# Will this change to a Trainium2 kernel pass its check?

The kernel runs 3 model parts in a row (swinl, fnetl, tinyllama) on the 8 cores of one Trainium2 chip. It is written with Tile and Bass and kept as a source tree under src/, which a build step joins into one file. The check builds it, runs it in the instruction-level simulator with the race detector on, and compares the outputs with a reference. The source before the change passes.

## The change

~~~diff
--- a/src/common/gather.py
+++ b/src/common/gather.py
@@ -4,7 +4,7 @@
     phys = logical_to_physical_core_id(arm.logical - arm.logical % 8, arm.node_id_4)
     to = CoreAddress.from_physical(phys)
     return to.pnc, to.rid, get_dma_mask_from_physical(arm.pa.phys, phys)
-def to_rank0(k, name, pieces, own, *after):
+def to_rank0(k, name, pieces, *after):
     got, sent = k.tc.alloc_semaphore(f"{name}_got", fresh=True), k.tc.alloc_semaphore(f"{name}_sent")
     n, g = len(pieces(0)), k.nc.gpsimd
     chip = [ArmIdentity(i, n=512) for i in range(8)]
@@ -23,5 +23,4 @@
             g.sem_inc(sent, n * (16 - engines))
     k.at[name] = got, total
     k.sent.append((sent, 16 * n))
-    k.at[name + "_own"] = k.pool_side.load(own)
 
--- a/src/common/kernel.py
+++ b/src/common/kernel.py
@@ -9,16 +9,13 @@
         self.pe, self.act, self.dve = Lane(tc, nc.tensor, "pe"), Lane(tc, nc.scalar, "act"), Lane(tc, nc.vector, "dve")
         self.pool, self.sp = Lane(tc, nc.gpsimd, "pool"), Lane(tc, nc.sync, "sp")
         self.arena = Arena(nc)
-        self.t, self.dram, self.at, self.sent = {}, {}, {}, []
+        self.t, self.at, self.sent = {}, {}, []
         self.bank_free = {b: () for b in range(8)}
         self.stream, self.exchange = Stream(self), Exchange(self)
         self.act_side, self.pool_side, self.sp_side = Side(self, self.act, "aside"), Side(self, self.pool, "pside"), Side(self, self.sp, "sside")
     def put(self, plan):
         for name, zone, offset, shape, dtype in plan:
             self.t[name] = self.arena.put(name, zone, offset, shape, dtype)
-    def put_dram(self, plan):
-        for name, shape, dtype in plan:
-            self.dram[name] = self.nc.dram_tensor(name, list(shape), dtype)
     def take(self, *banks):
         for b in banks:
             self.pe.wait(*self.bank_free[b])
@@ -31,12 +28,12 @@
         self.pool.mark(self.nc.gpsimd.memset(self.t["tiny"][:, 2:3], 0.0))
         early = dict(early)
         for name in list(early):
-            for other in self.arena.aliases(name) if name in self.t else ():
+            for other in self.arena.aliases(name):
                 early.setdefault(other, early[name])
         rest = [self.arena.psum[:]] + [t[:] for n, t in self.t.items() if n not in early]
         for lane in (self.pe, self.act, self.dve, self.pool):
             done[lane.sem, lane.n] = list(rest)
         for name, marks in early.items():
             for sem, n in marks:
-                done.setdefault((sem, n), []).append(self.t[name][:] if name in self.t else self.dram[name][:, :])
+                done.setdefault((sem, n), []).append(self.t[name][:])
 
--- a/src/schedule.py
+++ b/src/schedule.py
@@ -18,7 +18,6 @@
 from src.tinyllama import plan as tiny_plan
 def run(tc, ins, outs):
     k = Kernel(tc, ins)
-    k.put_dram(swinl_plan.DRAM)
     for plan in (consts.PLAN, swinl_plan.PLAN, fnetl_plan.PLAN, tiny_plan.PLAN):
         k.put(plan)
     done = {}
@@ -180,6 +179,7 @@
     down.residual(k, (3,))
     down.first_half(k, (3,))
     down.second_half(k)
+    k.sp.wait(k.at["red3_3_sent"])
     tokens.begin_second(k, 0, 2, 2)
     tokens.add(k, "red2_", 0, 2, 2)
     tokens.second_statistics(k, 0, 2, 2)
--- a/src/stores.py
+++ b/src/stores.py
@@ -8,8 +8,10 @@
     return {name: [k.at[m] for m in marks] for name, marks in ARRIVALS.items()}
 def run(k, outs):
     t, (y0, y1, y2) = k.t, outs
+    rows = y0.rearrange("(g r b) c -> r g b c", r=8, b=16)
+    for r in range(8):
+        k.nc.sync.dma_start(out=rows[r], in_=t["y0g"][:, r, :], cond=k.rank == 0)
     k.nc.sync.dma_start(out=y1[256:, :], in_=t["z_rows"][:], cond=k.rank == 0)
-    k.nc.sync.dma_start(out=y0[:, :], in_=k.dram["y0g"][:, :768], cond=k.rank == 0)
     k.nc.sync.dma_start(out=y2.rearrange("t (n c) -> t n c", n=4), in_=t["y2g"][32:], cond=k.rank == 0)
     k.nc.sync.dma_start(out=y1[:256, :].rearrange("(a p) c -> p a c", p=128), in_=t["y1g"][:], cond=k.rank == 0)
 
--- a/src/swinl/mlp.py
+++ b/src/swinl/mlp.py
@@ -78,6 +78,8 @@
     k.at[f"y0c{n}"] = copy(k, k.act, t["y0"][64:128, 384 * n : 384 * n + 384], out[64:128, :])
     k.give([k.at[f"y0c{n}"]], bank)
 def send_rows(k):
-    rows = k.dram["y0g"][:, :768].rearrange("(g r b) c -> r g b c", r=8, b=16)
-    to_rank0(k, "y0g", lambda r: [(rows[r], k.t["y0"][:])], [(rows[0], k.t["y0"][:])], *(k.at[f"{name}{n}"] for name in ("y0_", "y0c") for n in range(2)))
+    marks = [k.at[f"{name}{n}"] for name in ("y0_", "y0c") for n in range(2)]
+    to_rank0(k, "y0g", lambda r: [(k.t["y0g"][:, r, :], k.t["y0"][:])], *marks)
+    k.dve.wait(*marks, k.at["red5_sent"])
+    k.at["y0g_own"] = copy(k, k.dve, k.t["y0g"][:, 0, :], k.t["y0"][:])
 
--- a/src/swinl/plan.py
+++ b/src/swinl/plan.py
@@ -1,5 +1,4 @@
 from src.common.types import BF16, F32
-DRAM = [("y0g", [1024, 784], BF16)]
 PLAN = [
     ("w_q", "w_in", 0, [128, 6, 384], BF16),
     ("w_k", "w_in", 4608, [128, 6, 384], BF16),
@@ -46,6 +45,7 @@
     ("red5", "w_in", 0, [128, 5, 768], BF16),
     ("hidd", "w_in", 7680, [128, 3, 3, 128], BF16),
     ("part5", "w_in", 9984, [128, 5, 768], BF16),
+    ("y0g", "w_in", 7680, [128, 8, 768], BF16),
     ("hide", "x2", 21856, [128, 3, 2, 128], BF16),
     ("x1c", "w_o", 0, [128, 768], BF16),
 ]
~~~

## Review

The change moves y0g from a DRAM tensor into SBUF zone w_in at offset 7680, replaces the own-row load with a DVE copy, and adds a sync wait on red3_3_sent. The first question is what src/swinl/plan.py places in w_in and at which offsets and shapes.

~~~text
$ cat -n src/swinl/plan.py | sed -n '1,60p'
1	from src.common.types import BF16, F32
2	DRAM = [("y0g", [1024, 784], BF16)]
3	PLAN = [
4	    ("w_q", "w_in", 0, [128, 6, 384], BF16),
5	    ("w_k", "w_in", 4608, [128, 6, 384], BF16),
6	    ("w_v", "w_in", 9216, [128, 6, 384], BF16),
7	    ("vtab", "w_in", 13824, [128, 3, 480], BF16),
8	    ("w_o", "w_o", 0, [128, 6, 768], BF16),
9	    ("w_up1", "w_mlp1", 0, [128, 6, 384], BF16),
10	    ("w_dn1", "w_mlp1", 4608, [128, 3, 768], BF16),
11	    ("colb", "const", 1152, [128, 48], BF16),
12	    ("rows", "const", 1248, [6, 128], BF16),
13	    ("cols", "const", 1504, [128, 60], F32),
14	    ("b_o", "const", 1760, [1, 768], BF16),
15	    ("b_dn1", "const", 3296, [1, 768], BF16),
16	    ("st1", "const", 4832, [128, 2, 12], F32),
17	    ("mv1", "const", 4928, [128, 2, 4], F32),
18	    ("mx", "const", 4960, [128, 6, 4], F32),
19	    ("rs", "const", 5056, [128, 3, 8], F32),
20	    ("st2", "const", 5152, [128, 12], F32),
21	    ("mv2", "const", 5216, [128, 4], F32),
22	    ("xw", "w_in", 16704, [128, 2, 768], BF16),
23	    ("p", "w_in", 19776, [128, 2, 4, 256], BF16),
24	    ("xn", "w_l3", 0, [128, 2, 768], BF16),
25	    ("hT", "w_l3", 3072, [128, 6, 256], BF16),
26	    ("qT", "w_l3", 6144, [128, 3, 256], BF16),
27	    ("kT", "w_l3", 7680, [128, 3, 256], BF16),
28	    ("v", "w_l3", 9216, [128, 2, 12, 33], BF16),
29	    ("pT", "w_l3", 25088, [128, 4, 8, 128], BF16),
30	    ("mix", "w_l3", 14912, [128, 3, 2, 128], BF16),
31	    ("mix_got", "w_l3", 17984, [128, 3, 2, 128], BF16),
32	    ("mixT", "w_l3", 19520, [128, 2, 3, 4, 32], BF16),
33	    ("x_own", "w_l3", 33280, [128, 768], BF16),
34	    ("x_got", "w_l3", 21056, [128, 768], BF16),
35	    ("b_v", "w_l3", 24128, [1, 384], BF16),
36	    ("x1", "x2", 0, [128, 768], F32),
37	    ("xn2", "x2", 3072, [128, 768], BF16),
38	    ("y0", "x2", 4608, [128, 768], BF16),
39	    ("h2c", "x2", 6144, [128, 6, 48], BF16),
40	    ("h2de", "x2", 6720, [128, 480], BF16),
41	    ("h2cg", "w_l3", 45056, [128, 8, 6, 48], BF16),
42	    ("hidc", "w_l3", 49664, [128, 3, 3, 128], BF16),
43	    ("partc", "w_l3", 51968, [128, 6, 384], BF16),
44	    ("redc", "w_l3", 56576, [128, 6, 384], BF16),
45	    ("h2deg", "w_in", 0, [128, 8, 480], BF16),
46	    ("red5", "w_in", 0, [128, 5, 768], BF16),
47	    ("hidd", "w_in", 7680, [128, 3, 3, 128], BF16),
48	    ("part5", "w_in", 9984, [128, 5, 768], BF16),
49	    ("hide", "x2", 21856, [128, 3, 2, 128], BF16),
50	    ("x1c", "w_o", 0, [128, 768], BF16),
51	]
~~~

y0g at 7680 would span 8*768*2=12288 bytes, to 19968, over w_k, w_v, vtab, hidd, part5, xw from 16704, and p from 19776. Hazards: late part5 or hidd reads, other zone tenants, remote arrival before those reads, blocked queues. Who writes and reads hidd, part5, red5 and y0 in src/swinl/mlp.py?

~~~text
$ cat -n src/swinl/mlp.py | sed -n '1,80p'
1	from src.common.gather import to_rank0
2	from src.common.lanes import copy
3	from src.common.types import ACT, OP
4	from src.swinl.config import BATCHES, HIDDEN_TILES
5	from src.swinl.ln_in import col
6	from src.swinl.ln_mid import normalized
7	def up(k, batch, banks):
8	    nc, t = k.nc, k.t
9	    lo, hi = BATCHES[batch]
10	    h, w = normalized(k, batch, True), t["w_up1"][:].rearrange("p k (c m) -> p k m c", m=HIDDEN_TILES)
11	    k.pe.wait(k.at["w_up1"], k.at["h2cg" if batch == "c" else "h2deg"])
12	    for m in range(HIDDEN_TILES):
13	        k.take(banks[m])
14	        out = k.arena.bank(banks[m])[:, : 128 * (hi - lo)]
15	        for kt in range(6):
16	            inst = nc.tensor.matmul(out, lhsT=w[:, kt, m, :], rhs=h[:, :, kt, :], start=kt == 0, stop=kt == 5)
17	        gelu(k, batch, m, out, k.pe.mark(inst), banks[m])
18	def gelu(k, batch, m, out, ready, bank):
19	    blocks = BATCHES[batch][1] - BATCHES[batch][0]
20	    k.act.wait(ready)
21	    dst = k.t["hid" + batch][:, m].rearrange("p a (r b) -> p r a b", b=16)
22	    src = out.rearrange("p (r a b) -> p r a b", a=blocks, b=16)
23	    k.at[f"hid{batch}{m}"] = k.act.mark(k.nc.scalar.activation(dst, src, ACT.Gelu_apprx_tanh, bias=col(k, "b_up", m)))
24	    k.give([k.at[f"hid{batch}{m}"]], bank)
25	def down(k, batch, i, n, bank, lane, *after):
26	    nc, t = k.nc, k.t
27	    g, c = BATCHES[batch][0] + i, slice(384 * n, 384 * n + 384)
28	    k.pe.wait(k.at["w_dn1"], *(k.at[f"hid{batch}{m}"] for m in range(HIDDEN_TILES)))
29	    k.take(bank)
30	    out = k.arena.bank(bank)[:, :384]
31	    for m in range(HIDDEN_TILES):
32	        inst = nc.tensor.matmul(out, lhsT=t["hid" + batch][:, m, i, :], rhs=t["w_dn1"][:, m, c], start=m == 0, stop=m == 2)
33	    lane.wait(k.pe.mark(inst), *after)
34	    done = copy(k, lane, t["part5"][:, g, c], out)
35	    k.give([done], bank)
36	    k.at.setdefault(f"part5_{g}", []).append(done)
37	def down_channels(k, banks):
38	    nc, t = k.nc, k.t
39	    k.pe.wait(k.at["w_dn1"], *(k.at[f"hidc{m}"] for m in range(HIDDEN_TILES)))
40	    done = []
41	    for j in range(6):
42	        b = banks[j % len(banks)]
43	        k.take(b)
44	        out = k.arena.bank(b)[:, :384]
45	        for m in range(HIDDEN_TILES):
46	            inst = nc.tensor.matmul(out, lhsT=t["w_dn1"][:, m, 128 * j : 128 * j + 128], rhs=t["hidc"][:, m].rearrange("p a r -> p (a r)"), start=m == 0, stop=m == 2)
47	        lane = (k.dve, k.act)[j % 2]
48	        lane.wait(k.pe.mark(inst))
49	        done.append(copy(k, lane, t["partc"][:, j, :], out))
50	        k.give(done[-1:], b)
51	        if j % 2:
52	            dst, src = (t[name][:, j - 1 : j + 1, :].rearrange("p k r -> p (k r)") for name in ("redc", "partc"))
53	            k.exchange.send(f"redc{j // 2}", dst, src, done[-2:], rearrange="R (S b) f -> S (R b) f")
54	def send_parts(k, *after):
55	    k.exchange.send("red5", k.t["red5"][:], k.t["part5"][:], *(k.at[f"part5_{g}"] for g in range(5)), *after, rearrange="R (S b) g c -> S (R b) g c")
56	def finish(k, b0, *after):
57	    nc, t = k.nc, k.t
58	    k.take(b0, b0 + 1)
59	    k.pe.wait(k.at["red5"], k.at["consts"])
60	    for n in range(2):
61	        c, out = slice(384 * n, 384 * n + 384), k.arena.bank(b0 + n)[:80, :384]
62	        for g in range(5):
63	            at = 128 - 16 * g
64	            inst = nc.tensor.matmul(out, lhsT=t["wsel"][:, at : at + 80], rhs=t["red5"][:, g, c], start=g == 0, stop=g == 4)
65	        k.dve.wait(k.pe.mark(inst), k.at["x1b"], *after)
66	        k.at[f"y0_{n}"] = k.dve.mark(nc.vector.tensor_tensor(out=t["y0"][:80, c], in0=out, in1=t["x1"][:80, c], op=OP.add))
67	        k.give([k.at[f"y0_{n}"]], b0 + n)
68	def critical_rows(k, n, bank):
69	    nc, t = k.nc, k.t
70	    k.take(bank)
71	    k.pe.wait(k.at["xrow"], k.at["consts"])
72	    out = k.arena.bank(bank)[:, :384]
73	    for a in range(3):
74	        at = 128 - 16 * (5 + a)
75	        x = t["xrow"][:, a].rearrange("b r (j c) -> b j r c", c=16)[:, 3 * n : 3 * n + 3]
76	        inst = nc.tensor.matmul(out, lhsT=t["wsel"][:16, at : at + 128], rhs=x, start=a == 0, stop=a == 2)
77	    k.act.wait(k.pe.mark(inst))
78	    k.at[f"y0c{n}"] = copy(k, k.act, t["y0"][64:128, 384 * n : 384 * n + 384], out[64:128, :])
79	    k.give([k.at[f"y0c{n}"]], bank)
80	def send_rows(k):
~~~

The layout lines showed y0g would share bytes with hidd, part5, xw and p. The question here is how to_rank0 in src/common/gather.py orders its sends, which semaphores it increments on rank 0, and what the own load did.

~~~text
$ cat -n src/common/gather.py | sed -n '1,30p'
1	from concourse.libnrt import ArmIdentity
2	from concourse.replica_groups import CoreAddress, get_dma_mask_from_physical, logical_to_physical_core_id
3	def route(arm):
4	    phys = logical_to_physical_core_id(arm.logical - arm.logical % 8, arm.node_id_4)
5	    to = CoreAddress.from_physical(phys)
6	    return to.pnc, to.rid, get_dma_mask_from_physical(arm.pa.phys, phys)
7	def to_rank0(k, name, pieces, own, *after):
8	    got, sent = k.tc.alloc_semaphore(f"{name}_got", fresh=True), k.tc.alloc_semaphore(f"{name}_sent")
9	    n, g = len(pieces(0)), k.nc.gpsimd
10	    chip = [ArmIdentity(i, n=512) for i in range(8)]
11	    total = n * sum(route(arm)[2].bit_count() for arm in chip if arm.logical % 8)
12	    k.pool.wait(*after)
13	    for arm in g.switch_core_id():
14	        rank = arm.logical % 8
15	        engines = 0
16	        if rank:
17	            pid, rid, mask = route(arm)
18	            engines = mask.bit_count()
19	            for dst, src in pieces(rank):
20	                g.remote_dma(dst, src, remote_sem=got, local_sem=sent, pid=pid, routing_id=rid, dma_engine_mask=mask)
21	            g.sem_inc(got, total)
22	        if engines < 16:
23	            g.sem_inc(sent, n * (16 - engines))
24	    k.at[name] = got, total
25	    k.sent.append((sent, 16 * n))
26	    k.at[name + "_own"] = k.pool_side.load(own)
~~~

Lines 7 to 26 of src/common/gather.py answer it: other ranks write rank 0 remotely after marks of their own y0. Lines 18 to 78 of src/swinl/mlp.py answered who uses part5, hidd and red5, and who writes y0: part5 is copied into by lanes and sent by the exchange. Open: rank r waits red5, yet rank 0's part5 pieces for other ranks may still be read when y0g lands. The question here is how the second half of src/schedule.py places send_rows and red5_sent waits.

~~~text
$ cat -n src/schedule.py | sed -n '93,172p'
93	    ln_mid.normalize(k)
94	    ln_mid.transposed(k)
95	    ln_mid.send(k, "h2c")
96	    ln_mid.to_channels(k)
97	    tables.transpose(k, (4, 5, 6))
98	    warm(k, 10, 7, hot(k, "w_v"))
99	    ln_mid.send(k, "h2de", k.at["h2cg"])
100	    k.stream.pieces(2, k.at["h2cg"], k.at["x1_1"], *(k.at[f"mix_got{m}_sent"] for m in range(3)))
101	    k.pe.wait(k.at["w_up1"])
102	    warm(k, 8, 7, hot(k))
103	    mlp.up(k, "c", (4, 5, 6))
104	    mlp.down_channels(k, (0, 1, 7))
105	    fourier.begin(k)
106	    mlp.up(k, "d", (4, 5, 6))
107	    warm(k, 2, 0, hot(k))
108	def fnetl(k):
109	    t, both = k.t, (k.dve, k.act)
110	    k.stream.pieces(2, k.at["redc2_sent"])
111	    for i in range(3):
112	        fourier.add(k, i)
113	    warm(k, 2, 0, hot(k))
114	    fourier.send_rows(k)
115	    fourier.positions(k, 2, 1, 7, k.act)
116	    warm(k, 2, 0, hot(k))
117	    fourier.channels(k, 2, 0, both)
118	    fourier.send(k, 2)
119	    fourier.positions(k, 0, 2, 2, k.dve)
120	    tokens.begin_first(k, 2, 3, 6)
121	    for a in range(2):
122	        fourier.channels(k, a, (4, 0)[a], both)
123	        fourier.send(k, a)
124	    tokens.add(k, "yf", 2, 3, 6)
125	    tokens.first(k, 2, 3, 6, tokens.nothing, tokens.nothing, lambda: tokens.begin_first(k, 0, 2, 2))
126	    k.stream.pieces(3, k.at["yf2"])
127	    tokens.send_transposed(k, "xT2", "x1hi", "xT2", 2, 3, 7, k.dve)
128	    tokens.low_part(k, 2)
129	    k.stream.pieces(6, k.at["xT2_sent"])
130	    mlp.up(k, "e", (4, 5, 0))
131	    gate_up.fold(k, 0)
132	    for i in range(3):
133	        for n in range(2):
134	            mlp.down(k, "d", i, n, (1, 6, 7)[(2 * i + n) % 3], (k.act, k.dve)[n])
135	    gate_up.fold(k, 1)
136	    fnetl_mlp.up(k, "xT2", (4, 5, 0, 1))
137	    tokens.add(k, "yf", 0, 2, 2)
138	    fnetl_mlp.down(k, 2, 2, 4, both)
139	    fnetl_mlp.send(k, 2)
140	    tokens.first(k, 0, 2, 2, tokens.nothing, tokens.nothing, lambda: [mlp.down(k, "e", 0, n, n, k.act) for n in range(2)])
141	    mlp.down(k, "e", 1, 0, 0, k.act)
142	    tokens.send_transposed(k, "xT01", "x1hi", "xT01", 0, 2, 7, k.dve)
143	    mlp.down(k, "e", 1, 1, 1, k.act)
144	    for a in range(2):
145	        tokens.low_part(k, a)
146	    tokens.begin_second(k, 2, 3, 6)
147	    mlp.send_parts(k, k.at["red2_2"])
148	    tokens.add(k, "red2_", 2, 3, 6)
149	    tokens.second_statistics(k, 2, 3, 6, tokens.nothing, lambda: mlp.critical_rows(k, 0, 0), lambda: mlp.critical_rows(k, 1, 1))
150	    tokens.second(k, 2, 3, 6)
151	    warm(k, 2, 7, hot(k))
152	    tokens.send_transposed(k, "z", "y1o", "xT2", 2, 3, 7, k.dve)
153	    k.stream.until("w_dn3_3", k.at["z_sent"])
154	    inputs.squares(k)
155	    inputs.scale(k, 6)
156	    gate_up.fold(k, 2, 3)
157	    fnetl_mlp.up(k, "xT01", (2, 3))
158	def tinyllama(k):
159	    inputs.sort(k)
160	    for a in range(2):
161	        gate_up.fold(k, 4 + a)
162	        gate_up.matmuls(k, (a,))
163	        for n in range(2):
164	            fnetl_mlp.down_half(k, a, 0, n, 6 + n)
165	        fnetl_mlp.send(k, a, k.at["z"])
166	    mlp.finish(k, 2, k.at["y0c0"], k.at["y0c1"])
167	    mlp.send_rows(k)
168	    gate_up.fold(k, 6, 7)
169	    gate_up.matmuls(k, (2, 3))
170	    inputs.rows(k, 7)
171	    gate_up.matmuls(k, (4, 5))
172	    gate_up.matmuls(k, (6, 7), (0,))
~~~

The question here is where the names of the exchange class, its send and its _sent marks are defined and used across the whole of src/.

~~~text
$ grep -rnE '_sent|class Exchange|exchange\.send|remote_dma|sem_clear' src
src/swinl/mix.py:13:    k.exchange.send(f"mix_got{m}", t["mix_got"][:, m], t["mix"][:, m], k.at[f"mix{m}"], rearrange="R (S b) i c -> S (R b) i c")
src/swinl/ln_mid.py:58:    k.exchange.send(name + "g", dst, src, *marks, *after, repeat="R p c -> S p R c")
src/swinl/ln_mid.py:67:    k.exchange.send("x1o", t["x1o"][:], t["x1c"][80:128, :], k.at["x1c0"], k.at["x1c1"], rearrange="R (a b) (S c) -> S (R b) a c", sizes={"a": 3, "S": 8})
src/swinl/mlp.py:53:            k.exchange.send(f"redc{j // 2}", dst, src, done[-2:], rearrange="R (S b) f -> S (R b) f")
src/swinl/mlp.py:55:    k.exchange.send("red5", k.t["red5"][:], k.t["part5"][:], *(k.at[f"part5_{g}"] for g in range(5)), *after, rearrange="R (S b) g c -> S (R b) g c")
src/schedule.py:63:    nc.gpsimd.remote_dma_hostgen_rebase()
src/schedule.py:74:    k.exchange.send("x_got", k.t["x_got"][:], k.t["x_own"][:], k.at["x_own"], rearrange="R (S b) f -> S (R b) f")
src/schedule.py:77:    k.stream.pieces(3, k.at["mix_got2_sent"], k.at["x_got_sent"])
src/schedule.py:100:    k.stream.pieces(2, k.at["h2cg"], k.at["x1_1"], *(k.at[f"mix_got{m}_sent"] for m in range(3)))
src/schedule.py:110:    k.stream.pieces(2, k.at["redc2_sent"])
src/schedule.py:129:    k.stream.pieces(6, k.at["xT2_sent"])
src/schedule.py:153:    k.stream.until("w_dn3_3", k.at["z_sent"])
src/common/exchange.py:1:class Exchange:
src/common/exchange.py:9:        i = k.nc.gpsimd.remote_dma_broadcast_einops(dst, src, remote_sem=got, local_sem=sent, **form)
src/common/exchange.py:11:        k.at[name + "_sent"] = sent, k.nc.gpsimd.remote_dma_broadcast_local_sem_inc
src/common/exchange.py:12:        k.sent.append(k.at[name + "_sent"])
src/common/gather.py:8:    got, sent = k.tc.alloc_semaphore(f"{name}_got", fresh=True), k.tc.alloc_semaphore(f"{name}_sent")
src/common/gather.py:20:                g.remote_dma(dst, src, remote_sem=got, local_sem=sent, pid=pid, routing_id=rid, dma_engine_mask=mask)
src/tinyllama/down.py:31:        k.exchange.send(f"red3_{n}", t["red3"][:, c], t["part3"][32:, c], done, rearrange="R (S b) f -> S (R b) f")
src/tinyllama/down.py:47:    k.exchange.send("y2g", t["y2g"][32:], t["y2"][:], done, repeat="R (n b) f -> S (R b) n f", sizes={"n": 4})
src/tinyllama/inputs.py:45:    k.exchange.send("rms", t["rms"][:], own[:16, :], m, repeat="R b f -> S (R b) f")
src/fnetl/tokens.py:94:    k.exchange.send(name, to.rearrange("p r a c -> p r (a c)") if hi - lo > 1 else to, own, done, repeat="R p f -> S p R f")
src/fnetl/tokens.py:97:    k.exchange.send(f"y1g{a}", dst, k.t["y1o"][:, a, :], k.at[f"y1o{a}"], repeat="R (h b) c -> S (R b) h c", sizes={"h": 8})
src/fnetl/mlp.py:32:        lane.wait(last[n], k.at[f"yf{a}_sent"])
src/fnetl/mlp.py:43:    k.act.wait(k.pe.mark(inst), k.at[f"yf{a}_sent"])
src/fnetl/mlp.py:49:    k.exchange.send(f"red2_{a}", t["red2"][:, a, :], t["part2"][:, a, :], k.at[f"part2_{a}"], *after, rearrange="R (S b) f -> S (R b) f")
src/fnetl/fourier.py:35:    k.exchange.send("xrow", k.t["xrow"][:], k.t["xs"][:], k.at["xs"], rearrange="R (S b) a c -> S b a R c")
src/fnetl/fourier.py:59:        lane.wait(k.at[f"yf_mm{a}_{n}"], k.at["x1o_sent"])
src/fnetl/fourier.py:65:    k.exchange.send(f"yf{a}", t["red2"][:, a, :], t["part2"][:, a, :], k.at[f"yf_part{a}"], *after, rearrange="R (S b) f -> S (R b) f")
~~~

Between line 147 and line 167 of src/schedule.py no wait on red5_sent is printed, so rank 0's part5 reads against incoming y0g stays open. Rank 0's stream.until at line 153 waits z_sent. Which other tiles in src/ lie in w_in, and at which offsets?

~~~text
$ grep -rnE '"w_in"' src
src/swinl/plan.py:4:    ("w_q", "w_in", 0, [128, 6, 384], BF16),
src/swinl/plan.py:5:    ("w_k", "w_in", 4608, [128, 6, 384], BF16),
src/swinl/plan.py:6:    ("w_v", "w_in", 9216, [128, 6, 384], BF16),
src/swinl/plan.py:7:    ("vtab", "w_in", 13824, [128, 3, 480], BF16),
src/swinl/plan.py:22:    ("xw", "w_in", 16704, [128, 2, 768], BF16),
src/swinl/plan.py:23:    ("p", "w_in", 19776, [128, 2, 4, 256], BF16),
src/swinl/plan.py:45:    ("h2deg", "w_in", 0, [128, 8, 480], BF16),
src/swinl/plan.py:46:    ("red5", "w_in", 0, [128, 5, 768], BF16),
src/swinl/plan.py:47:    ("hidd", "w_in", 7680, [128, 3, 3, 128], BF16),
src/swinl/plan.py:48:    ("part5", "w_in", 9984, [128, 5, 768], BF16),
src/common/arena.py:4:    "w_in": 24576,
src/tinyllama/plan.py:14:    ("hidT3", "w_in", 4608, [128, 6, 128], BF16),
src/tinyllama/plan.py:16:    ("y2", "w_in", 21248, [48, 512], BF16),
src/fnetl/plan.py:23:    ("x1f", "w_in", 19200, [128, 3, 128], F32),
~~~

The grep for the exchange names pointed to src/common/exchange.py lines 1 to 12 for the send and its sent mark. Which target does red5_sent have, and what does the pool engine wait for before a broadcast is triggered?

~~~text
$ cat -n src/common/exchange.py | sed -n '1,20p'
1	class Exchange:
2	    def __init__(self, k):
3	        self.k, self.n = k, 0
4	    def send(self, name, dst, src, *after, **form):
5	        k, tc = self.k, self.k.tc
6	        got, sent = tc.alloc_semaphore(f"got_{self.n}", fresh=True), tc.alloc_semaphore(f"sent_{self.n}")
7	        self.n += 1
8	        k.pool.wait(*after)
9	        i = k.nc.gpsimd.remote_dma_broadcast_einops(dst, src, remote_sem=got, local_sem=sent, **form)
10	        k.at[name] = got, i.ins.remote_sem_inc()
11	        k.at[name + "_sent"] = sent, k.nc.gpsimd.remote_dma_broadcast_local_sem_inc
12	        k.sent.append(k.at[name + "_sent"])
~~~

The list of w_in tenants shows x1f of src/fnetl/plan.py at 19200, 1536 bytes to 20736, which meets y0g up to 19968; hidT3 ends at 6144 and y2 starts at 21248, both outside. Where are x1f, hidd and part5 read and written in src/?

~~~text
$ grep -rnE '"x1f"|"vtab"|"xw"|"hidd"|"part5"|"hid" \+|"w_v"|"p"\]|red3_3|"y0g|"y0"' src
src/swinl/mlp.py:21:    dst = k.t["hid" + batch][:, m].rearrange("p a (r b) -> p r a b", b=16)
src/swinl/mlp.py:32:        inst = nc.tensor.matmul(out, lhsT=t["hid" + batch][:, m, i, :], rhs=t["w_dn1"][:, m, c], start=m == 0, stop=m == 2)
src/swinl/mlp.py:34:    done = copy(k, lane, t["part5"][:, g, c], out)
src/swinl/mlp.py:55:    k.exchange.send("red5", k.t["red5"][:], k.t["part5"][:], *(k.at[f"part5_{g}"] for g in range(5)), *after, rearrange="R (S b) g c -> S (R b) g c")
src/swinl/mlp.py:66:        k.at[f"y0_{n}"] = k.dve.mark(nc.vector.tensor_tensor(out=t["y0"][:80, c], in0=out, in1=t["x1"][:80, c], op=OP.add))
src/swinl/mlp.py:78:    k.at[f"y0c{n}"] = copy(k, k.act, t["y0"][64:128, 384 * n : 384 * n + 384], out[64:128, :])
src/swinl/mlp.py:81:    rows = k.dram["y0g"][:, :768].rearrange("(g r b) c -> r g b c", r=8, b=16)
src/swinl/mlp.py:82:    to_rank0(k, "y0g", lambda r: [(rows[r], k.t["y0"][:])], [(rows[0], k.t["y0"][:])], *(k.at[f"{name}{n}"] for name in ("y0_", "y0c") for n in range(2)))
src/swinl/plan.py:2:DRAM = [("y0g", [1024, 784], BF16)]
src/swinl/plan.py:6:    ("w_v", "w_in", 9216, [128, 6, 384], BF16),
src/swinl/plan.py:7:    ("vtab", "w_in", 13824, [128, 3, 480], BF16),
src/swinl/plan.py:22:    ("xw", "w_in", 16704, [128, 2, 768], BF16),
src/swinl/plan.py:38:    ("y0", "x2", 4608, [128, 768], BF16),
src/swinl/plan.py:47:    ("hidd", "w_in", 7680, [128, 3, 3, 128], BF16),
src/swinl/plan.py:48:    ("part5", "w_in", 9984, [128, 5, 768], BF16),
src/swinl/ln_in.py:23:    x, xn, ready = t["xw"], t["xn"], []
src/swinl/attention.py:15:        v = t["vtab"][i : i + 32, m, :]
src/swinl/attention.py:44:        inst = nc.scalar.activation(t["p"][:, p % 2, j, :], s[:, j, :], ACT.Exp, bias=t["mx"][:, p, j : j + 1])
src/swinl/attention.py:57:            inst = nc.tensor.transpose(out[:, 4 * j + 2 * kt + slot, :], t["p"][:, p % 2, 2 * j + slot, 128 * kt : 128 * kt + 128], t["ident"][:])
src/swinl/loads.py:10:    out = [(f"x{i}", t["xw"][:, i, :], x[128 * i : 128 * i + 128, :]) for i in range(2)]
src/swinl/loads.py:20:    m = side.load([(k.t["vtab"][32 * i : 32 * i + 32, lo : lo + n, :], table(i)) for i in range(4)])
src/swinl/qkv.py:38:    k.pe.wait(k.at["w_v"], k.at["colb_in"], k.at["ones"])
src/swinl/qkv.py:43:            inst = nc.tensor.matmul(out[:, i, :], lhsT=t["hT"][:, kt, 128 * i : 128 * i + 128], rhs=t["w_v"][:, kt, c], start=False, stop=kt == 5, skip_group_check=True)
src/schedule.py:48:    k.stream.until("w_v")
src/schedule.py:83:    warm(k, 10, 6, hot(k, "w_v"))
src/schedule.py:92:    warm(k, 4, 7, hot(k, "w_v"))
src/schedule.py:98:    warm(k, 10, 7, hot(k, "w_v"))
src/fnetl/tokens.py:79:    m = k.dve.mark(nc.vector.scalar_tensor_tensor(out=t["x1f"][:, a, :], in0=t["t1"][:, a, :], scalar=t["mv3"][:, a, 5:6], in1=t["gains"][:, 1, :], op0=OP.mult, op1=OP.add))
src/fnetl/tokens.py:81:    k.at[f"x1lo{a}"] = k.dve.mark(nc.vector.tensor_tensor(out=t["x1lo"][:, a, :], in0=t["x1f"][:, a, :], in1=t["x1hi"][:, a, :], op=OP.subtract))
src/fnetl/plan.py:23:    ("x1f", "w_in", 19200, [128, 3, 128], F32),
src/stores.py:2:    "y0g": ("y0g", "y0g_own"),
src/stores.py:12:    k.nc.sync.dma_start(out=y0[:, :], in_=k.dram["y0g"][:, :768], cond=k.rank == 0)
~~~

The question here is how src/fnetl/tokens.py uses x1f in low_part, and on which engine.

~~~text
$ cat -n src/fnetl/tokens.py | sed -n '1,80p'
1	from src.common import norm
2	from src.common.lanes import copy
3	from src.common.types import BF16, OP
4	def window(k, h):
5	    return k.t["wsel"][:, 128 - 16 * h : 256 - 16 * h]
6	def columns(k, lo, hi, bank):
7	    n, ap = hi - lo, k.arena.bank(bank)
8	    return ap[:, : 128 * n], ap[:, 128 * n : 130 * n], ap[:, 130 * n : 131 * n]
9	def eps(k, lo, hi, bank):
10	    k.nc.tensor.matmul(columns(k, lo, hi, bank)[1], lhsT=k.t["ones_f"][:], rhs=k.t["eps_row"][:, : 2 * (hi - lo)], start=False, stop=False, skip_group_check=True)
11	def begin_first(k, lo, hi, bank):
12	    nc, t = k.nc, k.t
13	    k.take(bank)
14	    k.pe.wait(k.at["xrow"], k.at["consts"], k.at["mean8"], k.at["eps_row"])
15	    x = t["xrow"][:, lo:hi].rearrange("b a r (j c) -> b j a r c", c=16)
16	    for h in range(8):
17	        nc.tensor.matmul(columns(k, lo, hi, bank)[0], lhsT=window(k, h)[:16], rhs=x[:, h], start=h == 0, stop=False, skip_group_check=True)
18	    eps(k, lo, hi, bank)
19	def begin_second(k, lo, hi, bank):
20	    nc, t = k.nc, k.t
21	    k.take(bank)
22	    k.pe.wait(k.at["rows2"], *(k.at[f"{name}{a}"] for name in ("x1hi", "x1lo") for a in range(lo, hi)))
23	    v = columns(k, lo, hi, bank)[0]
24	    nc.tensor.matmul(v, lhsT=t["blk8"][:], rhs=t["rows2"][:, 4, :].unsqueeze(1).to_broadcast([8, hi - lo, 128]), start=True, stop=False, skip_group_check=True)
25	    for name in ("x1hi", "x1lo"):
26	        nc.tensor.matmul(v, lhsT=t["ident"][:], rhs=t[name][:, lo:hi, :], start=False, stop=False, skip_group_check=True)
27	    eps(k, lo, hi, bank)
28	def add(k, name, lo, hi, bank):
29	    nc, t = k.nc, k.t
30	    k.pe.wait(*(k.at[f"{name}{a}"] for a in range(lo, hi)))
31	    for h in range(8):
32	        inst = nc.tensor.matmul(columns(k, lo, hi, bank)[0], lhsT=window(k, h), rhs=t["red2"][:, lo:hi, 128 * h : 128 * h + 128], start=False, stop=h == 7, skip_group_check=True)
33	    k.at[f"v_{name}{lo}"] = k.pe.mark(inst)
34	def nothing():
35	    pass
36	def statistics(k, name, lo, hi, bank, meanwhile):
37	    nc, t, n = k.nc, k.t, hi - lo
38	    tiles, token, deviation = columns(k, lo, hi, bank)
39	    mv = t["mv3"][:, lo:hi, :]
40	    k.dve.wait(k.at[f"v_{name}{lo}"], k.at["gains"])
41	    for i in range(n):
42	        m = k.dve.mark(nc.vector.bn_stats(out=t["st3"][:, lo + i, :], in_=tiles[:, 128 * i : 128 * i + 128]))
43	    k.dve.wait(m)
44	    for i in range(n):
45	        m = k.dve.mark(nc.vector.bn_aggr(out=mv[:, i, 0:2], in_=t["st3"][:, lo + i, :]))
46	    meanwhile[0]()
47	    k.pe.wait(m)
48	    m = k.pe.mark(nc.tensor.matmul(deviation, lhsT=t["dev8"][:], rhs=mv[:, :, 0], start=False, stop=True, skip_group_check=True))
49	    k.dve.wait(m)
50	    for i in range(n):
51	        d = deviation[:, i : i + 1]
52	        m = k.dve.mark(nc.vector.scalar_tensor_tensor(out=mv[:, i, 1:2], in0=d, scalar=d, in1=mv[:, i, 1:2], op0=OP.mult, op1=OP.add))
53	    meanwhile[1]()
54	    k.pe.wait(m)
55	    m = k.pe.mark(nc.tensor.matmul(token, lhsT=t["mean8"][:], rhs=mv[:, :, 0:2], start=False, stop=True, skip_group_check=True))
56	    meanwhile[2]()
57	    k.dve.wait(m)
58	    m = k.at[f"mean_{name}{lo}"] = k.dve.mark(nc.vector.tensor_copy(mv[:, :, 2:4], token.rearrange("p (a c) -> p a c", c=2)))
59	    k.at[f"rstd_{name}{lo}"] = norm.rsqrt(k, mv[:, :, 5], mv[:, :, 3], m)
60	def normalize(k, name, lo, hi, bank, i, out):
61	    nc, t = k.nc, k.t
62	    tiles = columns(k, lo, hi, bank)[0].rearrange("p (a c) -> p a c", c=128)
63	    k.dve.wait(k.at[f"mean_{name}{lo}"])
64	    for a in range(lo, hi):
65	        m = k.dve.mark(nc.vector.scalar_tensor_tensor(out=t["t1"][:, a, :], in0=tiles[:, a - lo], scalar=t["mv3"][:, a, 2:3], in1=t["gains"][:, i, :], op0=OP.subtract, op1=OP.mult))
66	    k.give([m], bank)
67	    k.dve.wait(m, k.at[f"rstd_{name}{lo}"])
68	    for a in range(lo, hi):
69	        k.at[f"{out}{a}"] = k.dve.mark(nc.vector.scalar_tensor_tensor(out=t[out][:, a, :], in0=t["t1"][:, a, :], scalar=t["mv3"][:, a, 5:6], in1=t["gains"][:, i + 1, :], op0=OP.mult, op1=OP.add))
70	def first(k, lo, hi, bank, *meanwhile):
71	    statistics(k, "yf", lo, hi, bank, meanwhile or (nothing,) * 3)
72	    normalize(k, "yf", lo, hi, bank, 0, "x1hi")
73	def second_statistics(k, lo, hi, bank, *meanwhile):
74	    statistics(k, "red2_", lo, hi, bank, meanwhile or (nothing,) * 3)
75	def second(k, lo, hi, bank):
76	    normalize(k, "red2_", lo, hi, bank, 2, "y1o")
77	def low_part(k, a):
78	    nc, t = k.nc, k.t
79	    m = k.dve.mark(nc.vector.scalar_tensor_tensor(out=t["x1f"][:, a, :], in0=t["t1"][:, a, :], scalar=t["mv3"][:, a, 5:6], in1=t["gains"][:, 1, :], op0=OP.mult, op1=OP.add))
80	    k.dve.wait(m, k.at[f"x1hi{a}"])
~~~

Lines 77 to 81 of src/fnetl/tokens.py show x1f touched on DVE in low_part, ahead of z at line 152 of src/schedule.py. The open question of the part5 reads depends on how the simulator orders a broadcast's reads against its semaphores. Which files of lib/concourse hold remote_dma_broadcast and its local and remote increments?

~~~text
$ grep -rnE 'remote_dma_broadcast|def remote_dma\b|def remote_sem_inc' lib/concourse
(library or docs, not printed)
~~~

The grep pointed to lib/concourse/tile.py lines 647 to 677 for the meaning of the broadcast counts. What guarantee do those lines give between sent and the reuse of a source?

~~~text
$ cat -n lib/concourse/tile.py | sed -n '625,700p'
(library or docs, not printed)
~~~

For sends with local_sem= on a slot of a tc.collective, lines 655 and 666 of lib/concourse/tile.py ask for an executed wait on all that was sent on the slot, ahead of a signal after which a peer may write over a source. Rank r knows rank 0's z, sent after red5. Closed by read lines: x1f, hidd, counts. Open and heaviest: rank 0's part5 reads for other ranks against arriving y0g. Does the check report that pair?

## Verdict

1. y0g moves from DRAM to w_in 7680, length 8*768*2=12288, end 19968. It covers hidd (7680), part5 (9984 to 17664) and x1f from 19200. Before, remote rows landed in DRAM, away from these tiles.
2. hidd: PE reads it for part5 (src/swinl/mlp.py 32 to 36); red5 waits those copies, finish waits red5, send_rows waits y0. Closed.
3. x1f: DVE uses it in low_part (schedule.py 145), before z (152); line 165 makes each sender's pool wait z before y0g. Closed.
4. Own copy: DVE waits the y0 marks and red5_sent. No printed line makes red5's send wait for that copy, so a cycle is unlikely.
5. Counts of y0g_got are unchanged.
6. part5: rank 0 sends a piece to each rank. Rank r knows by red5 that its own piece arrived, not that rank 0 has read the others. Its y0g row block at 7680+1536r meets part5 for r=1 to 6. The red5_sent wait stands on each rank's own DVE, for that rank's own sends, and does not hold the remote writers' pool. Ring order through z could help, but was not shown. Open, and weighed as firing: likely a data race.

Forecast: data race.

## The check

~~~text
tile_stack_swinl_fnetl_tinyllama.py: 37 modules, 1572 lines
E   concourse.bass_interp.WorkerRaceCondition: Worker process crashed during simulation: 1 (exit code 1)
E   Worker 1 raised bass_rust.RaceCondition: Multi-core race on timed_kernel/y0g_154: prior op issued by core 0, current op issued by core 3 (detected on core 0)
E   WRITE(timed_kernel/y0g_154) without proper synchronization with prior op READ(timed_kernel/part5_153) that updates sent_17 to 16, but this WRITE only waited on sent_17 >= 0. The prior op reads the source of core 0's remote-DMA group 17: 8 of 8 directions arrived; core 0 semaphore 163: arrival value 12, this WRITE is ordered after 0; core 4 semaphore 163: arrival value 12, this WRITE is ordered after 0; core 2 semaphore 163: arrival value 12, this WRITE is ordered after 0; core 6 semaphore 163: arrival value 12, this WRITE is ordered after 0; core 1 semaphore 163: arrival value 12, this WRITE is ordered after 0; core 3 semaphore 163: arrival value 12, this WRITE is ordered after 16; core 7 semaphore 163: arrival value 12, this WRITE is ordered after 0; core 5 semaphore 163: arrival value 14, this WRITE is ordered after 0 (semaphore values counted in increments since the start of the program).
E   Prior Instruction I-1503 :  PL RemoteDMABroadcastHostgenTriggerAnt wait:S[got_15]>=16 out=[dt.bfloat16@timed_kernel/red5_151_set:[[3840, 128], [1, 3840]]] in=[dt.bfloat16@timed_kernel/part5_153_set:[[3840, 128], [1, 3840]]] contiguous_bytes=7680 remote_sem=163 remote_sem_name=got_17 local_sem_update=SyncUpdate(sync_type='semaphore', id=164, ant_name='sent_17', update_mode='sem-add-imm', update_value=16, update_reg=None) src_stride_d=4194304 src_stride_i=262144 src_stride_j=0 dst_stride_s=4194304 dst_stride_i=262144 dst_stride_j=0 dim_i=16 dim_j=1 dst_shared=False cce=0 cce_dtype=0 replica_group_size=8 port_peer_only=False  layer=timed_kernel
E   Current Instruction I-1765 :  PL RemoteDMAHostgenTriggerAnt out=[dt.bfloat16@timed_kernel/y0g_154_set+2304:[[6144, 128], [1, 768]]] in=[dt.bfloat16@timed_kernel/y0_143_set:[[768, 128], [1, 768]]] local_sem_update=SyncUpdate(sync_type='semaphore', id=174, ant_name='y0g_sent', update_mode='sem-add-imm', update_value=16, update_reg=None) dma_engine_masks=[65535] alu_ops=[0] n_srcs=[1] n_dsts=[1] dst_core_ids=[4] dst_routing_ids=[0] dst_write_sems=[173] dst_write_sem_names=['y0g_got'] src_core_ids=[256] src_read_sems=[256] src_read_sem_names=['']  layer=timed_kernel
E   Prior READ AP: PhysicalAccessPattern(ap=[[3840, 16], [1, 3840]], offset=0, dtype=dt.bfloat16, dynamic_ap_info=None, memref='timed_kernel/part5_153', memsetref='timed_kernel/part5_153_set', shape_register=None, bass_ap=None)
E   Current WRITE AP: PhysicalAccessPattern(ap=[[6144, 128], [1, 768]], offset=2304, dtype=dt.bfloat16, dynamic_ap_info=None, memref='timed_kernel/y0g_154', memsetref='timed_kernel/y0g_154_set', shape_register=None, bass_ap=None)
E   Shadow view of prior READ:1291
E   Shadow view of current WRITE:1523
E   Prior Instruction Traceback:
E     File "test_sim_stack_swinl_fnetl_tinyllama.py", line 1161, in test_tile_stack_swinl_fnetl_tinyllama
E       _rtest()
E     File "test_sim_stack_swinl_fnetl_tinyllama.py", line 867, in test_tile_stack_swinl_fnetl_tinyllama
E       _ret = tile_stack_swinl_fnetl_tinyllama_kernel(tc, ins, outs)
E     File "src/main.py:6, in tile_stack_swinl_fnetl_tinyllama_kernel
E       schedule__run(tc, ins, outs)
E     File "src/schedule.py:27, in schedule__run
E       schedule__fnetl(k)
E     File "src/schedule.py:146, in schedule__fnetl
E       swinl_mlp__send_parts(k, k.at["red2_2"])
E     File "src/swinl/mlp.py:55, in swinl_mlp__send_parts
E       k.exchange.send("red5", k.t["red5"][:], k.t["part5"][:], *(k.at[f"part5_{g}"] for g in range(5)), *after, rearrange="R (S b) g c -> S (R b) g c")
E     File "src/common/exchange.py:9, in send
E       i = k.nc.gpsimd.remote_dma_broadcast_einops(dst, src, remote_sem=got, local_sem=sent, **form)
E     File "concourse/bass.py", line 830, in remote_dma_broadcast_einops
E   Current Instruction Traceback:
E     File "test_sim_stack_swinl_fnetl_tinyllama.py", line 1161, in test_tile_stack_swinl_fnetl_tinyllama
E       _rtest()
E     File "test_sim_stack_swinl_fnetl_tinyllama.py", line 867, in test_tile_stack_swinl_fnetl_tinyllama
E       _ret = tile_stack_swinl_fnetl_tinyllama_kernel(tc, ins, outs)
E     File "src/main.py:6, in tile_stack_swinl_fnetl_tinyllama_kernel
E       schedule__run(tc, ins, outs)
E     File "src/schedule.py:28, in schedule__run
E       schedule__tinyllama(k)
E     File "src/schedule.py:166, in schedule__tinyllama
E       swinl_mlp__send_rows(k)
E     File "src/swinl/mlp.py:82, in swinl_mlp__send_rows
E       common_gather__to_rank0(k, "y0g", lambda r: [(k.t["y0g"][:, r, :], k.t["y0"][:])], *marks)
E     File "src/common/gather.py:20, in common_gather__to_rank0
E       g.remote_dma(dst, src, remote_sem=got, local_sem=sent, pid=pid, routing_id=rid, dma_engine_mask=mask)
1 failed
~~~

## Finding the cause

The output answered that the pair is reported: core 3 writes y0g on core 0 without order against the read of part5 by group 17, red5; the write only waited on sent_17 >= 0. z could carry that wait. What does send_transposed in src/fnetl/tokens.py wait for and name?

~~~text
$ cat -n src/fnetl/tokens.py | sed -n '76,100p'
76	    normalize(k, "red2_", lo, hi, bank, 2, "y1o")
77	def low_part(k, a):
78	    nc, t = k.nc, k.t
79	    m = k.dve.mark(nc.vector.scalar_tensor_tensor(out=t["x1f"][:, a, :], in0=t["t1"][:, a, :], scalar=t["mv3"][:, a, 5:6], in1=t["gains"][:, 1, :], op0=OP.mult, op1=OP.add))
80	    k.dve.wait(m, k.at[f"x1hi{a}"])
81	    k.at[f"x1lo{a}"] = k.dve.mark(nc.vector.tensor_tensor(out=t["x1lo"][:, a, :], in0=t["x1f"][:, a, :], in1=t["x1hi"][:, a, :], op=OP.subtract))
82	def send_transposed(k, name, src, dst, lo, hi, bank, lane):
83	    nc, t = k.nc, k.t
84	    k.take(bank)
85	    pt = k.arena.bank(bank, dtype=BF16)[:, : 128 * (hi - lo)]
86	    for a in range(lo, hi):
87	        k.pe.wait(k.at[f"{src}{a}"])
88	        inst = nc.tensor.transpose(pt[:, 128 * (a - lo) : 128 * (a - lo) + 128], t[src][:, a, :], t["ident"][:])
89	    lane.wait(k.pe.mark(inst))
90	    own = t["xTo"][:, lo:hi, :].rearrange("p a c -> p (a c)")
91	    done = copy(k, lane, own, pt)
92	    k.give([done], bank)
93	    to = t[dst][:]
94	    k.exchange.send(name, to.rearrange("p r a c -> p r (a c)") if hi - lo > 1 else to, own, done, repeat="R p f -> S p R f")
95	def send_rows(k, a):
96	    dst = k.t["y1g"][:, a, :].rearrange("p (h c) -> p h c", h=8)
97	    k.exchange.send(f"y1g{a}", dst, k.t["y1o"][:, a, :], k.at[f"y1o{a}"], repeat="R (h b) c -> S (R b) h c", sizes={"h": 8})
~~~

A handshake can have each rank's pool wait for arrivals of z from every rank ahead of y0g. The question here is which lines of src/ name the mark z or rms and wait for them.

~~~text
$ grep -rnE 'at\["z"\]|at\["rms"\]|at\["z_sent"\]|pool\.wait' src
src/schedule.py:152:    k.stream.until("w_dn3_3", k.at["z_sent"])
src/schedule.py:164:        fnetl_mlp.send(k, a, k.at["z"])
src/common/norm.py:14:    k.pool.wait(*after)
src/common/exchange.py:8:        k.pool.wait(*after)
src/common/gather.py:12:    k.pool.wait(*after)
src/common/kernel.py:27:            self.pool.wait((sem, n))
src/tinyllama/inputs.py:14:    k.dve.wait(k.at["z"], k.at["v_red2_2"])
src/tinyllama/gate_up.py:31:    k.act.wait(k.at[f"gu{c}"], k.at["rms"])
src/tinyllama/gate_up.py:32:    k.dve.wait(k.act.mark(nc.scalar.activation(th, g, ACT.Tanh, scale=t["rms"][:, 0:1])), k.at["rms"])
~~~

The order of a wait on pool against the next trigger depends on the lane class. The question here is whether Lane.wait in src/common/lanes.py emits at once, defers to the next instruction, or skips known marks.

~~~text
$ cat -n src/common/lanes.py | sed -n '1,40p'
1	class Lane:
2	    def __init__(self, tc, engine, name):
3	        self.e, self.sem, self.n, self.seen = engine, tc.alloc_semaphore(f"{name}_lane"), 0, {}
4	    def mark(self, inst):
5	        inst.then_inc(self.sem, 1)
6	        self.n += 1
7	        return self.sem, self.n
8	    def wait(self, *marks):
9	        for m in marks:
10	            if isinstance(m, list):
11	                self.wait(*m)
12	                continue
13	            sem, n = m
14	            if self.seen.get(sem.num, 0) < n:
15	                self.e.wait_ge(sem, n)
16	                self.seen[sem.num] = n
17	    def then(self, inst):
18	        m = self.mark(inst)
19	        self.wait(m)
20	        return m
21	def copy(k, lane, dst, src):
22	    return lane.mark(k.nc.scalar.copy(dst, src) if lane is k.act else k.nc.vector.tensor_copy(dst, src))
~~~

The send of red2 at line 49 of src/fnetl/mlp.py takes further marks. The question here is whether the after argument of line 165 in the old src/schedule.py reaches the pool for both a.

~~~text
$ cat -n src/fnetl/mlp.py | sed -n '24,52p'
24	    for m in range(HIDDEN_TILES):
25	        k.pe.wait(k.at[f"hid2_{lo}_{m}"])
26	        for n in range(2):
27	            inst = nc.tensor.matmul(k.arena.bank(b0 + n), lhsT=t["hid2"][:, m, a, :], rhs=t["w_dn2"][:, m, 512 * n : 512 * n + 512], start=m == 0, stop=m == 3)
28	            if m == 3:
29	                last.append(k.pe.mark(inst))
30	    done = []
31	    for n, lane in enumerate(lanes):
32	        lane.wait(last[n], k.at[f"yf{a}_sent"])
33	        done.append(copy(k, lane, t["part2"][:, a, 512 * n : 512 * n + 512], k.arena.bank(b0 + n)))
34	        k.give([done[n]], b0 + n)
35	    k.at[f"part2_{a}"] = done
36	def down_half(k, a, lo, n, bank):
37	    nc, t = k.nc, k.t
38	    k.take(bank)
39	    k.pe.wait(k.at["w_dn2"], *(k.at[f"hid2_{lo}_{m}"] for m in range(HIDDEN_TILES)))
40	    c = slice(512 * n, 512 * n + 512)
41	    for m in range(HIDDEN_TILES):
42	        inst = nc.tensor.matmul(k.arena.bank(bank), lhsT=t["hid2"][:, m, a, :], rhs=t["w_dn2"][:, m, c], start=m == 0, stop=m == 3)
43	    k.act.wait(k.pe.mark(inst), k.at[f"yf{a}_sent"])
44	    done = copy(k, k.act, t["part2"][:, a, c], k.arena.bank(bank))
45	    k.give([done], bank)
46	    k.at.setdefault(f"part2_{a}", []).append(done)
47	def send(k, a, *after):
48	    t = k.t
49	    k.exchange.send(f"red2_{a}", t["red2"][:, a, :], t["part2"][:, a, :], k.at[f"part2_{a}"], *after, rearrange="R (S b) f -> S (R b) f")
~~~

The question here is how lines 144 to 168 of src/schedule.py now stand around the red5 send, the z send and send_rows.

~~~text
$ cat -n src/schedule.py | sed -n '142,168p'
142	    mlp.down(k, "e", 1, 1, 1, k.act)
143	    for a in range(2):
144	        tokens.low_part(k, a)
145	    tokens.begin_second(k, 2, 3, 6)
146	    mlp.send_parts(k, k.at["red2_2"])
147	    tokens.add(k, "red2_", 2, 3, 6)
148	    tokens.second_statistics(k, 2, 3, 6, tokens.nothing, lambda: mlp.critical_rows(k, 0, 0), lambda: mlp.critical_rows(k, 1, 1))
149	    tokens.second(k, 2, 3, 6)
150	    warm(k, 2, 7, hot(k))
151	    tokens.send_transposed(k, "z", "y1o", "xT2", 2, 3, 7, k.dve)
152	    k.stream.until("w_dn3_3", k.at["z_sent"])
153	    inputs.squares(k)
154	    inputs.scale(k, 6)
155	    gate_up.fold(k, 2, 3)
156	    fnetl_mlp.up(k, "xT01", (2, 3))
157	def tinyllama(k):
158	    inputs.sort(k)
159	    for a in range(2):
160	        gate_up.fold(k, 4 + a)
161	        gate_up.matmuls(k, (a,))
162	        for n in range(2):
163	            fnetl_mlp.down_half(k, a, 0, n, 6 + n)
164	        fnetl_mlp.send(k, a, k.at["z"])
165	    mlp.finish(k, 2, k.at["y0c0"], k.at["y0c1"])
166	    mlp.send_rows(k)
167	    gate_up.fold(k, 6, 7)
168	    gate_up.matmuls(k, (2, 3))
~~~

Line 49 of src/fnetl/mlp.py and line 164 of src/schedule.py showed that the pool waits for z from every rank before send_rows; Lane.wait emits at once, unless the lane has already waited for that count. The patch puts the red5_sent wait on each rank's pool before its z. Does z then carry the order to the y0g writers?

The message names core 3's remote write of y0g block 3 into core 0 (I-1765, src/common/gather.py 20) against core 0's read of part5 by remote group 17, red5 (I-1503, src/swinl/mlp.py 55). The new y0g entry in src/swinl/plan.py at 7680 set it off: block 3 starts at 7680+3*1536=12288, inside part5, which starts at 9984. Core 3 is ordered after its own red5 arrival (16), but after 0 of the arrivals at the seven other cores and after sent_17 >= 0. The added red5_sent wait stands on the receiver's DVE before its own copy, so it holds no remote writer. With y0g in DRAM those writes met no part5 bytes.

~~~diff
--- a/src/schedule.py
+++ b/src/schedule.py
@@ -148,6 +148,7 @@
     tokens.second_statistics(k, 2, 3, 6, tokens.nothing, lambda: mlp.critical_rows(k, 0, 0), lambda: mlp.critical_rows(k, 1, 1))
     tokens.second(k, 2, 3, 6)
     warm(k, 2, 7, hot(k))
+    k.pool.wait(k.at["red5_sent"])
     tokens.send_transposed(k, "z", "y1o", "xT2", 2, 3, 7, k.dve)
     k.stream.until("w_dn3_3", k.at["z_sent"])
     inputs.squares(k)
~~~

Likely passes: core 0 triggers z only after its part5 reads are complete, each rank's pool waits for all z arrivals before its red2_0 send, and its y0g trigger follows on that pool, so the write is ordered after sent_17 reaches 16. No cycle is expected, since red5 needs nothing from z.

~~~text
tile_stack_swinl_fnetl_tinyllama.py: 37 modules, 1573 lines
Relative error of output 0 in the simulator: 4.289e-03
Relative error of output 1 in the simulator: 5.456e-03
Relative error of output 2 in the simulator: 6.962e-03
1 passed
~~~

## Why

The change places y0g in SBUF zone w_in at 7680, so block 3, which core 3 writes on core 0, starts at 7680+3*1536=12288, inside part5 (9984 to 17664). The check stopped with RaceCondition: against core 0's red5 read of part5, that remote write was ordered after sent_17 >= 0, not 16, and, of the listed arrivals, only after core 3's own. The red5_sent wait added in src/swinl/mlp.py stands on DVE, after the to_rank0 call. With a pool wait on red5_sent added ahead of the z send in src/schedule.py, and the existing pool wait for z before send_rows, the check passed. In these runs remote y0g rows landing on part5 failed when no wait for red5_sent preceded the z send, and held when one did on pool; rows landing in DRAM held without it.

Read before the verdict: src/swinl/plan.py:1-60, src/swinl/mlp.py:1-80, src/common/gather.py:1-30, src/schedule.py:93-172, src/common/exchange.py:1-20, src/fnetl/tokens.py:1-80, lib/concourse/tile.py:625-700.
